# Will this change to a Trainium2 kernel pass its check?

The kernel runs 3 model parts in a row (unet, mamba780, pythia1b) on the 8 cores of one Trainium2 chip. It is written with Tile and Bass and kept as a source tree under src/, which a build step joins into one file. The check builds it, runs it in the instruction-level simulator with the race detector on, and compares the outputs with a reference. The source before the change passes.

## The change

~~~diff
--- a/src/mamba/rows.py
+++ b/src/mamba/rows.py
@@ -51,7 +51,6 @@
     (eng.copy if WHO[x] == "a" else eng.tensor_copy)(dst, bank[:]).then_inc(copied(k, x)[0], 1)
 def partial_send(k, j):
     k.pool.wait_ge(k.sem("mg.r24"), 64)
-    k.pool.wait_ge(k.sem("pa.ac"), 1)
     for x in range(3 * j, 3 * j + 3):
         k.pool.wait_ge(*copied(k, x))
     src = k.sb["pb"][:, j] if j < 2 else k.sb["pb2"][:]
--- a/src/schedule.py
+++ b/src/schedule.py
@@ -27,7 +27,7 @@
     after_gather(k, 0, k.act)
     stream.issue_by(k.act, k.sem("w.mo"), mamba.output_loads(k))
     prep.dmas(k)
-    warm(k, 22, k.ps[7])
+    warm(k, 27, k.ps[7])
     conv.convolve1(k)
     after_gather(k, 0, k.sp)
     stream.issue(k, unet.L_C2, unet.taps(k, 2, TAPS) + q[:1])
@@ -36,7 +36,7 @@
     stream.issue(k, unet.L_K, key[:1] + q[1:] + key[1:])
     stream.issue_by(k.act, k.sem("w.v"), unet.value(k))
     stream.issue_by(k.act, k.sem("w.o"), unet.out(k))
-    warm(k, 20, k.ps[0])
+    warm(k, 25, k.ps[0])
     conv.convolve2(k)
     after_sends(k, 1, k.pool)
     stream.issue_by(k.pool, k.sem("w.qkv"), pythia.attention(k, "q"))
@@ -49,7 +49,7 @@
     stream.issue_by(k.pool, k.sem("w.qkv"), pythia.attention(k, "v"))
     prep.columns(k, k.ps[7])
     prep.diagonals(k)
-    warm(k, 18, k.ps[5])
+    warm(k, 24, k.ps[5])
     attention.run(k, p_prep.dmas)
     conv.send(k, 3, "gB")
     prep.gains(k)
@@ -148,7 +148,7 @@
 def pythia_layer(k):
     b = k.ps
     k.sp.wait_ge(k.sem("mo.xp"), 1)
-    k.sp.wait_ge(k.sem("mo.l"), 64)
+    k.sp.wait_ge(k.sem("mg.r24"), 64)
     stream.issue(k, pythia.L_PO, pythia.out(k) + pythia.down(k, 1))
     m_output.sum24(k, b[6])
     rows.partial_pe(k, 5, b[1], (k.sem("mg.t"), 3))
@@ -174,6 +174,7 @@
     k.pe.wait_ge(*rows.copied(k, 5))
     p_attention.scores(k, b[3], b[1])
     p_attention.softmax(k, b[1])
+    k.pool.wait_ge(*stream.loaded(k, pythia.L_DN1))
     for j in range(3):
         rows.partial_send(k, j)
     ffn.up(k, b[0], range(0, 4))
@@ -203,6 +204,7 @@
     for n in range(5):
         k.pool.wait_ge(k.sem(f"agl{n}"), PIECES)
     k.pool.wait_ge(k.sem("mg.l"), 16 * 6)
+    k.pool.wait_ge(k.sem("mo.l"), 64)
     k.pool.wait_ge(k.sem("mr.l"), 16 * 3)
     sends_done(k, 4)
 def store(k, out, dram):
~~~

## Review

The diff removes a wait on pa.ac in partial_send of src/mamba/rows.py, adds pool waits for L_DN1 and for mo.l, and changes sp's wait before the L_PO stream to mg.r24. What do the hunks around lines 145 to 210 of src/schedule.py place before and after those waits on sp and pool?

~~~text
$ cat -n src/schedule.py | sed -n '140,219p'
140	    gate.turn(k, 0, b[2])
141	    rows.copy(k, 2, b[4])
142	    rows.squares_send(k)
143	    rows.partial_pe(k, 3, b[0], (k.sem("mo.x"), 4))
144	    rows.copy(k, 3, b[0])
145	    load_table(k, SQRT)
146	    rows.partial_pe(k, 4, b[3], (k.sem("mg.out"), 3))
147	    rows.copy(k, 4, b[3])
148	def pythia_layer(k):
149	    b = k.ps
150	    k.sp.wait_ge(k.sem("mo.xp"), 1)
151	    k.sp.wait_ge(k.sem("mo.l"), 64)
152	    stream.issue(k, pythia.L_PO, pythia.out(k) + pythia.down(k, 1))
153	    m_output.sum24(k, b[6])
154	    rows.partial_pe(k, 5, b[1], (k.sem("mg.t"), 3))
155	    rows.copy(k, 5, b[1])
156	    p_norm.mean(k, b[6][:, 312:336])
157	    rows.partial_pe(k, 6, b[2], (k.sem("mg.t"), 4))
158	    rows.copy(k, 6, b[2])
159	    rows.squares_scale(k)
160	    p_norm.variance(k, b[6][:, 336:360])
161	    load_table(k, EXP)
162	    rows.partial_pe(k, 7, b[7], rows.copied(k, 0))
163	    rows.partial_pe(k, 8, b[5], rows.copied(k, 1))
164	    p_norm.affine(k, 0, "ha")
165	    p_norm.affine(k, 1, "hm")
166	    p_output.begin(k)
167	    k.pe.wait_ge(*rows.copied(k, 2))
168	    for i, out in enumerate((b[4][:, 0:48], b[4][:, 48:96], b[6][:, 0:48])):
169	        p_qkv.project(k, i, out)
170	    rows.copy(k, 7, b[7])
171	    rows.copy(k, 8, b[5])
172	    k.pe.wait_ge(*rows.copied(k, 3))
173	    p_qkv.finish(k, b[4][:, 0:96], b[6][:, 0:48], b[0])
174	    k.pe.wait_ge(*rows.copied(k, 5))
175	    p_attention.scores(k, b[3], b[1])
176	    p_attention.softmax(k, b[1])
177	    for j in range(3):
178	        rows.partial_send(k, j)
179	    ffn.up(k, b[0], range(0, 4))
180	    k.pe.wait_ge(k.sem("pq.dv"), 3)
181	    p_attention.turn(k, b[3], b[4])
182	    p_attention.mix(k, b[6])
183	    ffn.up(k, b[0], range(4, 8))
184	    load_table(k, GELU)
185	    ffn.gelu(k, b[0])
186	    p_output.partial(k, b[1])
187	    p_output.send(k, b[1])
188	    on_rank0_wait(k, "un.rows", GAIN, "y0.ok")
189	def last_rows(k, y1):
190	    b = k.ps
191	    rows.finish(k, 0, b[2], rows.copied(k, 8))
192	    rows.send(k, y1[0], 0)
193	    rows.finish(k, 1, b[5])
194	    rows.send(k, y1[1], 1)
195	    rows.finish(k, 2, b[7])
196	    p_output.reduce_dve(k)
197	    rows.send(k, y1[2], 2)
198	    p_output.rows(k, b[0])
199	    for j in range(3):
200	        k.pool.wait_ge(k.sem(f"mo.own{j}"), 48)
201	        on_rank0_wait(k, f"mo.rows{j}", GAIN, f"y1.{j}")
202	    k.pool.wait_ge(k.sem("po.y"), 16)
203	    for n in range(5):
204	        k.pool.wait_ge(k.sem(f"agl{n}"), PIECES)
205	    k.pool.wait_ge(k.sem("mg.l"), 16 * 6)
206	    k.pool.wait_ge(k.sem("mr.l"), 16 * 3)
207	    sends_done(k, 4)
208	def store(k, out, dram):
209	    with k.tc.If(k.rank(k.sp) == 0):
210	        k.nc.sync.dma_start(out=out, in_=dram)
211	def run(k):
212	    arena.place(k, unet.PLAN)
213	    arena.place(k, mamba.PLAN)
214	    arena.place(k, pythia.PLAN)
215	    arena.banks(k)
216	    y0 = k.nc.dram_tensor("y0_rows", [512, 1280], BF)
217	    y1 = [k.nc.dram_tensor(f"y1_rows{j}", [128, 1536], BF) for j in range(3)]
218	    with arena.section(k, "unet"):
219	        unet_layer(k)
~~~

Lines 148 to 178 show sp waiting for mo.xp and mo.l before stream.issue of L_PO, and rows.partial_send, whose waits are on pool, after p_attention.softmax in program order. Hazards in view: the L_PO loads may overwrite tiles, partial_send loses pa.ac, and a new wait for L_DN1 stands ahead of the sends. Where in src are mo.l, mg.r24, pa.ac, mo.xp and L_DN1 incremented, waited or defined?

~~~text
$ grep -rnE 'mo\.l"|mg\.r24|pa\.ac|mo\.xp|L_DN1|L_PO|L_DN\b|def loaded|w\.mo"' src
src/mamba/output.py:10:    turn(k, [(dst, s["yT"][:, ch, 384 - LAST : 384]) for ch, dst in enumerate(rows)]).then_inc(k.sem("mo.xp"), 1)
src/mamba/output.py:12:    a.wait_ge(k.sem("mo.xp"), 1)
src/mamba/output.py:22:    turn(k, zip(columns(turned, 12, LAST), columns(x[:], 12))).then_inc(k.sem("mo.xp"), 1)
src/mamba/output.py:23:    a.wait_ge(k.sem("mo.xp"), 2)
src/mamba/output.py:27:    pe.wait_ge(k.sem("w.mo"), 16 * 3)
src/mamba/output.py:36:    here, sent = k.sem("mg.r24"), k.sem("mo.l")
src/mamba/output.py:45:    pe.wait_ge(k.sem("mg.r24"), 64)
src/mamba/output.py:51:    v.wait_ge(k.sem("mg.r24"), 64)
src/mamba/rows.py:53:    k.pool.wait_ge(k.sem("mg.r24"), 64)
src/mamba/rows.py:54:    k.pool.wait_ge(k.sem("pa.ac"), 1)
src/pythia/output.py:6:from src.pythia.plan import L_DN0, L_DN1, L_PO
src/pythia/output.py:16:    pe.wait_ge(ring(k, L_PO), TURN * (L_PO // RING + 1))
src/pythia/output.py:21:    for load in (L_DN0, L_DN1):
src/pythia/plan.py:20:L_VP, L_UP0, L_UP1, L_DN0, L_PO, L_DN1 = range(MAMBA_LOADS, MAMBA_LOADS + 6)
src/pythia/attention.py:27:    a.activation(s["pe1"][:, 0 : PAST + 1], bank[0:TOK, 0 : PAST + 1], ACT.Exp, bias=mx[:, 0:1], accum_out=mx[:, 1:2]).then_inc(k.sem("pa.ac"), 1)
src/pythia/attention.py:28:    v.wait_ge(k.sem("pa.ac"), 1)
src/pythia/attention.py:36:    pe.wait_ge(k.sem("pa.ac"), 1)
src/schedule.py:28:    stream.issue_by(k.act, k.sem("w.mo"), mamba.output_loads(k))
src/schedule.py:150:    k.sp.wait_ge(k.sem("mo.xp"), 1)
src/schedule.py:151:    k.sp.wait_ge(k.sem("mo.l"), 64)
src/schedule.py:152:    stream.issue(k, pythia.L_PO, pythia.out(k) + pythia.down(k, 1))
src/schedule.py:225:        k.sp.wait_ge(*stream.loaded(k, pythia.L_DN1))
src/common/stream.py:5:def loaded(k, i):
~~~

The grep gives src/mamba/output.py line 36 as the naming of mo.l and mg.r24, and src/pythia/attention.py line 27 as the increment of pa.ac. Three questions remain: does mo.l differ from mg.r24, which tiles are read or written by the 24-part exchange, and who increments mo.xp in src/mamba/output.py?

~~~text
$ cat -n src/mamba/output.py | sed -n '1,65p'
1	from src.common.exchange import to_all
2	from src.common.kernel import ALU, AXIS, BF
3	from src.common.roots import by_act
4	from src.common.turn import columns, turn
5	from src.mamba.config import EPS, INNER, LAST
6	def residual_rows(k, bank_a, bank_b):
7	    s, a = k.sb, k.act
8	    wide, fold, x = bank_a[:].bitcast(BF), bank_b[:].bitcast(BF), s["xrow"]
9	    rows = columns(wide[0:LAST], 8) + columns(fold[0:LAST], 2)
10	    turn(k, [(dst, s["yT"][:, ch, 384 - LAST : 384]) for ch, dst in enumerate(rows)]).then_inc(k.sem("mo.xp"), 1)
11	    by = x[:, 0:1280].rearrange("p (r q) -> p r q", q=160)
12	    a.wait_ge(k.sem("mo.xp"), 1)
13	    a.copy(by[:, :, 0:128], wide[0:LAST, 0:1024].rearrange("p (r q) -> p r q", q=128))
14	    for h in range(2):
15	        a.copy(by[:, :, 128 + h : 160 : 2], fold[0:LAST, 128 * h : 128 * h + 128].rearrange("p (r c) -> p r c", r=8)).then_inc(k.sem("mo.x"), 1)
16	    a.wait_ge(k.sem("mo.x"), 2)
17	    a.copy(x[:, 1280:1536], x[:, 0:256]).then_inc(k.sem("mo.x"), 1)
18	def residual_turn(k, bank):
19	    s, pe, a, x = k.sb, k.pe, k.act, k.sb["xrow"]
20	    turned = bank[:].bitcast(BF)[:, 0 : 12 * LAST]
21	    pe.wait_ge(k.sem("mo.x"), 3)
22	    turn(k, zip(columns(turned, 12, LAST), columns(x[:], 12))).then_inc(k.sem("mo.xp"), 1)
23	    a.wait_ge(k.sem("mo.xp"), 2)
24	    a.copy(s["xres"][:].rearrange("p c t -> p (c t)"), turned).then_inc(k.sem("mo.x"), 1)
25	def partial24(k, bank):
26	    s, pe, a, p = k.sb, k.pe, k.act, k.pool
27	    pe.wait_ge(k.sem("w.mo"), 16 * 3)
28	    pe.wait_ge(k.sem("mg.t"), 1)
29	    for m in range(3):
30	        for n in range(3):
31	            mm = pe.matmul(bank[32 * n : 32 * n + 32, :], s["gT24"][:, m], s["wor"][:, m, 512 * n : 512 * n + 512], start=(m == 0), stop=(m == 2),
32	                           tile_position=(0, 32 * n))
33	    mm.then_inc(k.sem("mo.pe24"), 1)
34	    a.wait_ge(k.sem("mo.pe24"), 1)
35	    a.copy(s["p24"][:], bank[0:96, :]).then_inc(k.sem("mo.p24"), 1)
36	    here, sent = k.sem("mg.r24"), k.sem("mo.l")
37	    p.wait_ge(k.sem("mg.sq"), 1)
38	    to_all(k, s["ssg24"][:].unsqueeze(2), s["ssq"][128 - LAST : 128, 2:3], "R p i -> S p R i", here, sent)
39	    p.wait_ge(k.sem("mo.p24"), 1)
40	    for n in range(3):
41	        to_all(k, s["r24"][:, :, 512 * n : 512 * n + 512], s["p24"][32 * n : 32 * n + LAST, :], "R (h a) c -> S (R a) h c", here, sent, h=2)
42	def sum24(k, bank):
43	    s, pe, v, dv = k.sb, k.pe, k.dve, k.sem("mo.dv24")
44	    bank_s = bank[:, 12 * LAST : 13 * LAST]
45	    pe.wait_ge(k.sem("mg.r24"), 64)
46	    for ch in range(12):
47	        for h in range(2):
48	            mm = pe.matmul(bank[:, LAST * ch : LAST * ch + LAST], s["r24"][:, h, 128 * ch : 128 * ch + 128], s["pick"][0:96, 32 + 24 * h : 56 + 24 * h],
49	                           start=(h == 0), stop=(h == 1))
50	    mm.then_inc(k.sem("mo.pe24"), 1)
51	    v.wait_ge(k.sem("mg.r24"), 64)
52	    v.tensor_reduce(s["rs24"][:], s["ssg24"][:], AXIS.X, ALU.add).then_inc(dv, 1)
53	    v.wait_ge(dv, 1)
54	    v.tensor_scalar(s["dgs"][:], s["eye"][0:LAST, 0:LAST], s["rs24"][:], None, ALU.mult).then_inc(dv, 1)
55	    pe.wait_ge(dv, 2)
56	    pe.matmul(bank_s, s["ones_f"][0:LAST, :], s["dgs"][:]).then_inc(k.sem("mo.pe24"), 1)
57	    v.wait_ge(k.sem("mo.pe24"), 3)
58	    v.tensor_scalar(s["rsb"][:], bank_s, 1.0 / INNER, EPS, ALU.mult, ALU.add).then_inc(dv, 1)
59	    by_act(k, s["rsb"][:], dv, 3, k.sem("mo.rs"), 1)
60	    v.wait_ge(dv, 4)
61	    y = bank[:, 0 : 12 * LAST].rearrange("p (c t) -> p c t", t=LAST)
62	    v.tensor_tensor(s["xf"][:], y, s["rsb"][:].unsqueeze(1).to_broadcast([128, 12, LAST]), ALU.mult).then_inc(dv, 1)
63	    v.wait_ge(dv, 5)
64	    v.wait_ge(k.sem("mo.x"), 4)
65	    v.tensor_tensor(s["xT"][:, 0:12], s["xf"][:], s["xres"][:], ALU.add).then_inc(dv, 1)
~~~

The diff also removes pa.ac from partial_send in src/mamba/rows.py. Which tiles does partial_send read and write, who fills them, and which destination on the other cores does it write?

~~~text
$ cat -n src/mamba/rows.py | sed -n '1,80p'
1	from src.common.exchange import deal, to_rank0
2	from src.common.kernel import ALU, AXIS
3	from src.common.roots import by_pool
4	from src.mamba.config import CH, EPS, INNER, ROWS
5	BLOCKS = (2, 1, 0)
6	WHO = "ddadaaaaa"
7	def residual(k):
8	    s, p = k.sb, k.pool
9	    p.wait_ge(k.sem("un.y"), 4)
10	    deal(k, s["rx"][:, :, 0:1280], s["xt"][:, 0:3], "R (S a) i c -> S a i (R c)", k.sem("mr.x"), k.sem("mg.l"))
11	def repeat(k):
12	    k.pool.wait_ge(k.sem("mr.x"), 16)
13	    k.pool.tensor_copy(k.sb["rx"][:, :, 1280:CH], k.sb["rx"][:, :, 0:256]).then_inc(k.sem("mr.dup"), 1)
14	def spread(k, j, bank, *waits):
15	    s, i = k.sb, BLOCKS[j]
16	    for wait in ((k.sem("mr.dup"), 1), *waits):
17	        k.pe.wait_ge(*wait)
18	    for n in range(3):
19	        mm = k.pe.matmul(bank[32 * n : 32 * n + 32, :], s["eye_bf"][0:ROWS, 0:32], s["rx"][:, i, 512 * n : 512 * n + 512], tile_position=(0, 32 * n))
20	    mm.then_inc(k.sem("mr.sp"), 1)
21	    k.act.wait_ge(k.sem("mr.sp"), j + 1)
22	    k.act.copy(s["rxs"][:, i], bank[0:96, :]).then_inc(k.sem("mr.rx"), 1)
23	def squares_begin(k):
24	    k.pool.memset(k.sb["ssr"][:], 1.0)
25	def squares_send(k):
26	    k.pool.wait_ge(k.sem("mg.sq"), 3)
27	    for n in range(3):
28	        deal(k, k.sb["ssr"][32 * n : 32 * n + ROWS], k.sb["ssq"][:], "R (S a) i -> S a R i", k.sem("mr.s"), k.sem("mg.l"))
29	def squares_scale(k):
30	    v, dv, rs = k.dve, k.sem("mr.dv"), k.sb["rs"][:]
31	    v.wait_ge(k.sem("mr.s"), 48)
32	    v.tensor_reduce(rs, k.sb["ssr"][:].rearrange("p r i -> p i r"), AXIS.X, ALU.add).then_inc(dv, 1)
33	    v.wait_ge(dv, 1)
34	    v.tensor_scalar(rs, rs, 1.0 / INNER, EPS, ALU.mult, ALU.add).then_inc(dv, 1)
35	    k.pool.wait_ge(dv, 2)
36	    by_pool(k, rs).then_inc(k.sem("mr.pool"), 1)
37	def copied(k, x):
38	    return k.sem(f"mr.e{WHO[x]}"), WHO[: x + 1].count(WHO[x])
39	def partial_pe(k, x, bank, *waits):
40	    s, pe, i, n = k.sb, k.pe, BLOCKS[x // 3], x % 3
41	    for wait in ((k.sem("mg.t"), 2 + x // 3), *waits):
42	        pe.wait_ge(*wait)
43	    for m in range(3):
44	        mm = pe.matmul(bank[:], s["gT"][:, m, 128 * i : 128 * i + 128], s["wor"][:, m, 512 * n : 512 * n + 512], start=(m == 0), stop=(m == 2))
45	    mm.then_inc(k.sem("mr.pe"), 1)
46	def copy(k, x, bank):
47	    j, n = x // 3, x % 3
48	    eng = {"a": k.act, "d": k.dve}[WHO[x]]
49	    dst = (k.sb["pb"][:, j] if j < 2 else k.sb["pb2"][:])[:, 512 * n : 512 * n + 512]
50	    eng.wait_ge(k.sem("mr.pe"), x + 1)
51	    (eng.copy if WHO[x] == "a" else eng.tensor_copy)(dst, bank[:]).then_inc(copied(k, x)[0], 1)
52	def partial_send(k, j):
53	    k.pool.wait_ge(k.sem("mg.r24"), 64)
54	    k.pool.wait_ge(k.sem("pa.ac"), 1)
55	    for x in range(3 * j, 3 * j + 3):
56	        k.pool.wait_ge(*copied(k, x))
57	    src = k.sb["pb"][:, j] if j < 2 else k.sb["pb2"][:]
58	    deal(k, k.sb["rb"][:, BLOCKS[j]], src, "R (S a) c -> S (R a) c", k.sem(f"mr.r{j}"), k.sem("mr.l"))
59	def finish(k, j, bank, *waits):
60	    s, pe, v, i = k.sb, k.pe, k.dve, BLOCKS[j]
61	    for wait in ((k.sem(f"mr.r{j}"), 16), *waits):
62	        pe.wait_ge(*wait)
63	    for n in range(3):
64	        mm = pe.matmul(bank[32 * n : 32 * n + 32, :], s["pick"][:, 0:32], s["rb"][:, i, 512 * n : 512 * n + 512], tile_position=(0, 32 * n))
65	    mm.then_inc(k.sem("mr.fin"), 1)
66	    for wait in ((k.sem("mr.fin"), j + 1), (k.sem("mr.pool"), 1), (k.sem("mr.rx"), 3)):
67	        v.wait_ge(*wait)
68	    v.scalar_tensor_tensor(s["yb"][0:96, i], bank[0:96, :], s["rs"][:, i : i + 1], s["rxs"][:, i], ALU.mult, ALU.add).then_inc(k.sem("mr.y"), 1)
69	def send(k, dram, j):
70	    out = dram.rearrange("(s a) c -> s a c", s=8)
71	    def moves(r):
72	        return [(out[r, :, 512 * n : 512 * n + 512], k.sb["yb"][32 * n : 32 * n + ROWS, BLOCKS[j]]) for n in range(3)]
73	    k.pool.wait_ge(k.sem("mr.y"), j + 1)
74	    k.act.wait_ge(k.sem("mr.y"), j + 1)
75	    for dst, src in moves(0):
76	        k.act.dma_start(out=dst, in_=src).then_inc(k.sem(f"mo.own{j}"), 16)
77	    to_rank0(k, moves, f"mo.rows{j}")
~~~

Lines 35 to 41 of src/mamba/output.py give both names: mg.r24 is passed as here and mo.l as sent, for ssg24 and r24 filled from ssq and p24. Lines 52 to 58 of src/mamba/rows.py show partial_send writing rb on the dealt cores from pb and pb2. Which lines of src place p24, ssq, r24, rb, pb and pb2, and where?

~~~text
$ grep -rnE '"(p24|ssq|r24|rb|pb|pb2|ssg24|ring|pe1|rx|wor|xrow|yT)"|RING|PLAN = |def (place|section|banks|to_all|deal|to_rank0|sends_done)|^ +return .*ring' src
src/mamba/proj.py:5:    y, w = k.sb["yT"], k.sb["wub"]
src/mamba/proj.py:10:    y, w = k.sb["yT"], k.sb["wdt"]
src/mamba/proj.py:16:    whole(k, bank[:, 0:384], lambda ch: k.sb["wub"][:, ch, U + at : U + at + 128], lambda ch: k.sb["yT"][:, ch], k.sem("mj.pe"))
src/mamba/proj.py:18:    y, w = k.sb["yT"], k.sb["wz"]
src/mamba/norm.py:8:    y, sq = k.sb["yT"], k.sb["sq"]
src/mamba/output.py:8:    wide, fold, x = bank_a[:].bitcast(BF), bank_b[:].bitcast(BF), s["xrow"]
src/mamba/output.py:10:    turn(k, [(dst, s["yT"][:, ch, 384 - LAST : 384]) for ch, dst in enumerate(rows)]).then_inc(k.sem("mo.xp"), 1)
src/mamba/output.py:19:    s, pe, a, x = k.sb, k.pe, k.act, k.sb["xrow"]
src/mamba/output.py:31:            mm = pe.matmul(bank[32 * n : 32 * n + 32, :], s["gT24"][:, m], s["wor"][:, m, 512 * n : 512 * n + 512], start=(m == 0), stop=(m == 2),
src/mamba/output.py:35:    a.copy(s["p24"][:], bank[0:96, :]).then_inc(k.sem("mo.p24"), 1)
src/mamba/output.py:38:    to_all(k, s["ssg24"][:].unsqueeze(2), s["ssq"][128 - LAST : 128, 2:3], "R p i -> S p R i", here, sent)
src/mamba/output.py:41:        to_all(k, s["r24"][:, :, 512 * n : 512 * n + 512], s["p24"][32 * n : 32 * n + LAST, :], "R (h a) c -> S (R a) h c", here, sent, h=2)
src/mamba/output.py:48:            mm = pe.matmul(bank[:, LAST * ch : LAST * ch + LAST], s["r24"][:, h, 128 * ch : 128 * ch + 128], s["pick"][0:96, 32 + 24 * h : 56 + 24 * h],
src/mamba/output.py:52:    v.tensor_reduce(s["rs24"][:], s["ssg24"][:], AXIS.X, ALU.add).then_inc(dv, 1)
src/mamba/rows.py:10:    deal(k, s["rx"][:, :, 0:1280], s["xt"][:, 0:3], "R (S a) i c -> S a i (R c)", k.sem("mr.x"), k.sem("mg.l"))
src/mamba/rows.py:13:    k.pool.tensor_copy(k.sb["rx"][:, :, 1280:CH], k.sb["rx"][:, :, 0:256]).then_inc(k.sem("mr.dup"), 1)
src/mamba/rows.py:19:        mm = k.pe.matmul(bank[32 * n : 32 * n + 32, :], s["eye_bf"][0:ROWS, 0:32], s["rx"][:, i, 512 * n : 512 * n + 512], tile_position=(0, 32 * n))
src/mamba/rows.py:28:        deal(k, k.sb["ssr"][32 * n : 32 * n + ROWS], k.sb["ssq"][:], "R (S a) i -> S a R i", k.sem("mr.s"), k.sem("mg.l"))
src/mamba/rows.py:44:        mm = pe.matmul(bank[:], s["gT"][:, m, 128 * i : 128 * i + 128], s["wor"][:, m, 512 * n : 512 * n + 512], start=(m == 0), stop=(m == 2))
src/mamba/rows.py:49:    dst = (k.sb["pb"][:, j] if j < 2 else k.sb["pb2"][:])[:, 512 * n : 512 * n + 512]
src/mamba/rows.py:57:    src = k.sb["pb"][:, j] if j < 2 else k.sb["pb2"][:]
src/mamba/rows.py:58:    deal(k, k.sb["rb"][:, BLOCKS[j]], src, "R (S a) c -> S (R a) c", k.sem(f"mr.r{j}"), k.sem("mr.l"))
src/mamba/rows.py:64:        mm = pe.matmul(bank[32 * n : 32 * n + 32, :], s["pick"][:, 0:32], s["rb"][:, i, 512 * n : 512 * n + 512], tile_position=(0, 32 * n))
src/mamba/gate.py:25:    a.activation(s["sqj"][:], s["mg"][:, c], ACT.Square, accum_out=s["ssq"][:, c : c + 1]).then_inc(k.sem("mg.sq"), 1)
src/mamba/plan.py:7:PLAN = pack("CONST", 4096, [("tri", (P, 128), F32), ("ones_f", (P, 128), F32), ("mask4", (P, 512), BF), ("mask_f", (P, 512), F32)])
src/mamba/plan.py:10:PLAN += pack("MO", 0, [("wor", (P, 3, CH), BF)])
src/mamba/plan.py:11:PLAN += pack("UG", 0, [("rx", (ROWS, 3, CH), BF), ("r24", (96, 2, CH), BF), ("link", (P, 384), BF), ("put2", (P, 2, 128), BF), ("pb", (P, 2, CH), BF),
src/mamba/plan.py:12:                       ("ssg24", (LAST, 8), F32), ("ssr", (96, 8, 3), F32)])
src/mamba/plan.py:14:PLAN += pack("UG", 15360, [("p24", (96, 512), BF)])
src/mamba/plan.py:15:PLAN += pack("MA", 7680, [("rb", (P, 3, CH), BF)])
src/mamba/plan.py:20:PLAN += pack("UA", 2560, [("xrow", (LAST, CH), BF), ("xres", (P, 12, LAST), BF)])
src/mamba/plan.py:28:    ("tot", (P, 18), F32), ("er", (P, 18), F32), ("de", (P, 18), F32), ("et", (P, 18), F32), ("ssq", (P, 3), F32),
src/mamba/plan.py:30:PLAN += pack("UG", 12288, [("pb2", (P, CH), BF)])
src/mamba/plan.py:53:    return [(k.sb["wor"][:, m], by[:, m]) for m in range(3)]
src/mamba/prep.py:3:from src.common.stream import RING, TURN, ring
src/mamba/prep.py:60:        v.wait_ge(ring(k, i), TURN * (i // RING + 1))
src/pythia/output.py:3:from src.common.stream import RING, TURN, ring
src/pythia/output.py:16:    pe.wait_ge(ring(k, L_PO), TURN * (L_PO // RING + 1))
src/pythia/output.py:22:        pe.wait_ge(ring(k, load), TURN * (load // RING + 1))
src/pythia/plan.py:5:PLAN = pack("PK", 0, [("kT", (P, 2, TOK, 128), BF), ("pwq", (P, CHUNKS, HEAD), BF), ("pwk", (P, CHUNKS, HEAD), BF), ("pwv", (P, CHUNKS, HEAD), BF),
(69 lines in all)
~~~

The function loaded is defined at line 5 of src/common/stream.py, and the changed pool wait uses it. How does the stream choose ring slots and on which semaphores does it wait before it issues a load?

~~~text
$ cat -n src/common/stream.py | sed -n '1,50p'
1	RING = 8
2	TURN = 48
3	def ring(k, i):
4	    return k.sem(f"w{i % RING}")
5	def loaded(k, i):
6	    return ring(k, i), TURN * (i // RING + 1)
7	def issue(k, first, loads):
8	    for i, parts in enumerate(loads, first):
9	        assert len(parts) == 3
10	        if i >= RING:
11	            k.sp.wait_ge(ring(k, i), TURN * (i // RING))
12	        for dst, src in parts:
13	            k.sp.dma_start(out=dst, in_=src).then_inc(ring(k, i), 16)
14	def issue_by(eng, sem, parts):
15	    for dst, src in parts:
16	        eng.dma_start(out=dst, in_=src).then_inc(sem, 16)
~~~

Line 20 of src/pythia/plan.py numbers the loads L_DN0, L_PO and L_DN1. Which tiles does that plan place, at which offsets, and where do the loads of L_PO and L_DN1 land?

~~~text
$ cat -n src/pythia/plan.py | sed -n '1,75p'
1	from src.common.arena import pack
2	from src.common.kernel import BF, F32, P
3	from src.mamba.plan import L_KP, LOADS as MAMBA_LOADS
4	from src.pythia.config import CHUNKS, HEAD, NROWS, OWN, TOK, UP
5	PLAN = pack("PK", 0, [("kT", (P, 2, TOK, 128), BF), ("pwq", (P, CHUNKS, HEAD), BF), ("pwk", (P, CHUNKS, HEAD), BF), ("pwv", (P, CHUNKS, HEAD), BF),
6	                      ("vp", (P, TOK, HEAD), BF)])
7	PLAN += pack("MA", 0, [("kp", (P, TOK, HEAD), BF)])
8	PLAN += pack("UW", 0, [("wup", (P, CHUNKS, 128 * UP), BF)])
9	PLAN += [("wdown", (P, UP, 2048), BF, "MW", 0), ("pwo", (P, 2, 2048), BF, "MW", 32768)]
10	PLAN += pack("SPARE", 3584, [("prow", (NROWS, 128), BF), ("pcol", (P, NROWS), F32), ("rot", (64, 64), BF)])
11	PLAN += pack("UA", 1280, [("y2row", (TOK, 2048), BF)])
12	PLAN += pack("UA", 6400, [
13	    ("xT", (P, CHUNKS, TOK), BF), ("ha", (P, CHUNKS, TOK), BF), ("hm", (P, CHUNKS, TOK), BF), ("pgain", (P, 4, CHUNKS, TOK), BF), ("pt1", (P, CHUNKS, TOK), BF),
14	    ("xf", (P, OWN, TOK), F32), ("xsq", (P, OWN, TOK), BF), ("xh", (P, OWN, TOK), BF), ("rsb", (P, TOK), F32), ("lnm", (P, TOK), F32), ("lnr", (P, TOK), F32),
15	    ("dgs", (TOK, TOK), F32), ("qk", (P, 2, 2, TOK), BF), ("vT", (P, 2, TOK), F32), ("prod", (P, 2, TOK), F32), ("sS", (P, TOK), F32),
16	    ("pe1", (TOK, 130), BF), ("pT", (P, TOK), BF), ("dg2", (TOK, 2, TOK), F32), ("rp", (P, 2, TOK), F32), ("mixT", (P, 2, TOK), BF),
17	    ("upb", (P, UP, TOK), F32), ("hid", (P, UP, TOK), BF), ("eye8", (P, 128), BF)])
18	PLAN += pack("MA", 0, [("rv", (P, 8, 2 * TOK), F32), ("po", (P, CHUNKS, TOK), F32), ("ysl", (P, 2, TOK), F32),
19	                          ("y2s", (TOK, HEAD), BF), ("smx", (TOK, 4), F32)])
20	L_VP, L_UP0, L_UP1, L_DN0, L_PO, L_DN1 = range(MAMBA_LOADS, MAMBA_LOADS + 6)
21	def _thirds(dst, src, cuts):
22	    return [(dst[:, a:b], src[:, a:b]) for a, b in zip(cuts, cuts[1:])]
23	def _rows(x):
24	    return x.rearrange("(k p) n -> p k n", p=128)
25	def early(k):
26	    past = k.ins["pythia1b_k_past"].rearrange("b o s e -> s (b o) e")
27	    return [_thirds(k.sb["kp"], past, (0, 8, 16, 24))]
28	def attention(k, names):
29	    return [(k.sb[f"pw{x}"][:], _rows(k.ins[f"pythia1b_w_{x}"])) for x in names]
30	def values(k):
31	    return [_thirds(k.sb["vp"], k.ins["pythia1b_v_past"].rearrange("b o s e -> s (b o) e"), (0, 8, 16, 24))]
32	def up(k, half):
33	    cuts = (0, 3, 6, 8) if half == 0 else (8, 11, 14, 16)
34	    return [_thirds(k.sb["wup"], _rows(k.ins["pythia1b_w_up"]), cuts)]
35	def down(k, half):
36	    cuts = (0, 2, 3, 4) if half == 0 else (4, 6, 7, 8)
37	    return [_thirds(k.sb["wdown"], _rows(k.ins["pythia1b_w_down"]), cuts)]
38	def out(k):
39	    o, w = _rows(k.ins["pythia1b_w_o"]), k.sb["pwo"]
40	    return [[(w[:, 0], o[:, 0]), (w[:, 1, 0:1024], o[:, 1, 0:1024]), (w[:, 1, 1024:2048], o[:, 1, 1024:2048])]]
~~~

Plan lines put rb at MA 7680 and kp at MA 0, and wdown and pwo in MW; stream line 11 makes a load wait for its slot's count. Open: does rb overlap kp, and which mamba tiles lie below wdown and pwo? What sizes and regions do the tiles of the mamba plan have?

~~~text
$ cat -n src/mamba/plan.py | sed -n '1,60p'
1	from concourse import bass
2	from src.common.arena import pack
3	from src.common.kernel import BF, F32, P
4	from src.mamba.config import BC, CH, CHUNKS, EXTRA, HEADS, LAST, MINE, ROWS, U, WIDTH
5	from src.unet.plan import LOADS as UNET_LOADS
6	KC = CHUNKS + EXTRA
7	PLAN = pack("CONST", 4096, [("tri", (P, 128), F32), ("ones_f", (P, 128), F32), ("mask4", (P, 512), BF), ("mask_f", (P, 512), F32)])
8	PLAN += pack("MW", 0, [("wub", (P, KC, WIDTH), BF), ("wz", (P, KC, MINE), BF), ("wdt", (P, KC, HEADS), BF)])
9	PLAN += pack("CONST", 1632, [("tri_bf", (P, 128), BF), ("dah", (P, 18), BF), ("dal", (P, 18), BF), ("gT24", (P, 3, 32), BF)])
10	PLAN += pack("MO", 0, [("wor", (P, 3, CH), BF)])
11	PLAN += pack("UG", 0, [("rx", (ROWS, 3, CH), BF), ("r24", (96, 2, CH), BF), ("link", (P, 384), BF), ("put2", (P, 2, 128), BF), ("pb", (P, 2, CH), BF),
12	                       ("ssg24", (LAST, 8), F32), ("ssr", (96, 8, 3), F32)])
13	PLAN += pack("UG", 9216, [("yb", (P, 3, 512), BF)])
14	PLAN += pack("UG", 15360, [("p24", (96, 512), BF)])
15	PLAN += pack("MA", 7680, [("rb", (P, 3, CH), BF)])
16	PLAN += pack("UA", 6400, [
17	    ("E", (P, 18, 128), BF), ("vald", (P, 3, MINE), BF), ("vald2", (P, 2, MINE), BF), ("S1", (P, MINE), BF), ("S2", (P, MINE), BF),
18	    ("ysum", (P, 2, MINE), F32)])
19	PLAN += pack("UA", 19456, [("wcol", (P, 10), BF), ("pick", (P, 80), BF)])
20	PLAN += pack("UA", 2560, [("xrow", (LAST, CH), BF), ("xres", (P, 12, LAST), BF)])
21	PLAN += pack("MA", 0, [("sq", (P, CHUNKS, 384), BF)])
22	PLAN += pack("MA", 0, [("sz", (P, 3, MINE), BF), ("mg", (P, 3, MINE), BF), ("gT", (P, 3, 384), BF), ("sqj", (P, MINE), BF)])
23	PLAN += pack("MA", 7680, [("Rb", (P, 384), F32), ("uS", (P, 5, 392), BF), ("valT", (P, 3, 384), BF), ("putT", (P, 384), BF), ("getT", (P, 384), BF)])
24	PLAN += pack("MA", 16992, [
25	    ("dg", (P, 20, 128), BF), ("dskip", (P, 3, 128), BF), ("mvrow", (17, 128), BF), ("trow", (4, 640), BF), ("brow3", (1, 18), BF),
26	    ("gcol", (P, 17), F32), ("tapc", (P, 20), F32), ("b18", (P, 18), F32), ("skc", (P, 3), F32), ("rst", (P, 3), F32),
27	    ("dx", (P, 18), F32), ("dl", (P, 18), F32), ("dt", (P, 18), F32), ("da", (P, 18), F32), ("na", (P, 6), F32), ("nrl", (P, 18), F32),
28	    ("tot", (P, 18), F32), ("er", (P, 18), F32), ("de", (P, 18), F32), ("et", (P, 18), F32), ("ssq", (P, 3), F32),
29	    ("rs", (96, 3), F32), ("rs24", (24, 1), F32), ("pickx", (P, 80), F32)])
30	PLAN += pack("UG", 12288, [("pb2", (P, CH), BF)])
31	PLAN += pack("MA", 16992, [("rxs", (96, 3, 512), BF)])
32	FIRST = UNET_LOADS
33	L_U, L_UX, L_BC, L_BCX, L_Z, L_ZX, L_KP = range(FIRST, FIRST + 7)
34	LOADS = FIRST + 7
35	def _rows(dst, src):
36	    by = src.rearrange("(r q) n -> r q n", q=160)
37	    return [(dst[:, 0:8], src.rearrange("(r q) n -> q r n", q=160)[0:128])] + [(dst[:, 8 + h], by[:, 128 + h : 160 : 2]) for h in range(2)]
38	def _extra(dst, src):
39	    last = src[1408:1440].rearrange("(c h) n -> c h n", h=2)
40	    return [(dst[:, 10], src[1280:1408]), (dst[0:96, 11], src[1440:1536]), (dst[0:16, 12:14], last)]
41	def loads(k):
42	    wub, w = k.sb["wub"], {x: k.ins[f"mamba780_w_{x}"] for x in "zu"}
43	    mine = w["u"][:, bass.ds(k.rank(k.sp) * MINE, MINE)]
44	    out = []
45	    for dst, src in ((wub[:, :, U:BC], mine), (wub[:, :, BC:WIDTH], w["u"][:, 3072:3328]), (k.sb["wz"], w["z"])):
46	        out += [_rows(dst, src[0:1280]), _extra(dst, src)]
47	    return out
48	def dt_loads(k):
49	    dst, src = k.sb["wdt"], k.ins["mamba780_w_dt"]
50	    return _rows(dst, src[0:1280]) + _extra(dst, src)
51	def output_loads(k):
52	    by = k.ins["mamba780_w_o"].rearrange("(m p) n -> p m n", p=128)
53	    return [(k.sb["wor"][:, m], by[:, m]) for m in range(3)]
54	def vectors(k):
55	    s, ins = k.sb, {x: k.ins[f"mamba780_{x}"] for x in ("g_a", "taps", "dt_bias", "a_log", "skip", "g_o")}
56	    g, r = ins["g_a"], s["mvrow"]
57	    by = g[0:1280].rearrange("(r q) -> r q", q=160)
58	    out = [(r[0:8, :], by[:, 0:128], False)]
59	    out += [(r[8 + h : 9 + h, :].rearrange("o (r c) -> o r c", r=8), by[:, 128 + h : 160 : 2].unsqueeze(0), True) for h in range(2)]
60	    out += [(r[10:11, :], g[1280:1408].unsqueeze(0), False), (r[11:12, 0:96], g[1440:1536].unsqueeze(0), False)]
~~~

The plans name regions MA, MW, UG, UA and PK through pack, imported from src/common/arena.py. At what base offsets do those regions lie, do any of them share bytes, and what does pack round to?

~~~text
$ cat -n src/common/arena.py | sed -n '1,70p'
1	from contextlib import contextmanager
2	from src.common.kernel import BF, F32, P
3	BASE, END = 16640, 229344
4	SIZES = dict(CONST=8192, UW=33280, UG=23040, UA=19968, MO=9216, PK=49152, MA=27648, MW=29696, YT=7680, SPARE=4832)
5	START, _at = {}, BASE
6	for _name, _size in SIZES.items():
7	    START[_name] = _at
8	    _at += _size
9	assert _at <= END and not any(x % 256 for x in START.values()), START
10	def pack(region, byte, tensors):
11	    rows = []
12	    for name, shape, dtype in tensors:
13	        size = 2 if dtype == BF else 4
14	        for n in shape[1:]:
15	            size *= n
16	        rows.append((name, shape, dtype, region, byte))
17	        byte += (size + 31) // 32 * 32
18	    assert byte <= SIZES[region], (region, name, byte)
19	    return rows
20	def place(k, plan):
21	    for name, shape, dtype, region, byte in plan:
22	        k.sb[name] = k.nc.alloc_sbuf_tensor_at(name, list(shape), dtype, offset=START[region] + byte)
23	def banks(k):
24	    for i in range(8):
25	        k.ps[i] = k.nc.alloc_psum_tensor(f"bank{i}", [P, 512], F32)
26	@contextmanager
27	def section(k, name, ready=(), engines=("pe", "act", "dve", "pool", "sp")):
28	    k.sb.touched, k.ps.touched, done = frozenset(), frozenset(), {}
29	    with k.tc.tile_critical(name=name, done=done):
30	        yield
31	        tiles = [t[:] for t in (*(k.sb[n] for n in sorted(k.sb.touched)), *(k.ps[i] for i in sorted(k.ps.touched)))]
32	        for e in engines:
33	            fin = k.sem(f"{name}.{e}")
34	            getattr(k, e).nop().then_inc(fin, 1)
35	            done[(fin, 1)] = tiles
36	        for sem, tensors in ready:
37	            done[(k.sem(sem), 1)] = [t[:] for t in tensors]
~~~

Line 58 of src/mamba/rows.py calls deal, and output.py calls to_all, both imported from src/common/exchange.py. Do these functions make a core wait for its peers before writes land, and what do their here and sent semaphores count?

~~~text
$ cat -n src/common/exchange.py | sed -n '1,70p'
1	from concourse.replica_groups import get_cc_xor_peer_info
2	from src.common.kernel import CORES
3	PIECES = 64
4	def to_all(k, dst, src, pattern, arrived, local, **sizes):
5	    return k.pool.remote_dma_broadcast_einops(dst, src, remote_sem=arrived, local_sem=local, repeat=pattern, sizes=sizes or None)
6	def deal(k, dst, src, pattern, arrived, local):
7	    return k.pool.remote_dma_broadcast_einops(dst, src, remote_sem=arrived, local_sem=local, rearrange=pattern)
8	def arrival(k, n, piece):
9	    return k.sem(f"ag{n % 2}{piece}")
10	def gather160(k, n, buf, wide, fold, cut, sem, value):
11	    width = wide.shape[1]
12	    js = width // 128
13	    local = k.sem(f"agl{n}")
14	    def straight(piece, a, b):
15	        to_all(k, buf[:, 0:8, a:b], wide[:, a:b], "R p t -> S p R t", arrival(k, n, piece), local)
16	    k.pool.wait_ge(sem, value - 1)
17	    straight("A", 0, cut)
18	    k.pool.wait_ge(sem, value)
19	    for h in range(2):
20	        to_all(k, buf[:, 8 + h, 0:width], fold[h : 32 * js : 2, :], "R (j c) t -> S (R c) (j t)", arrival(k, n, "F"), local, j=js)
21	    straight("B", cut, width)
22	def engines(rank):
23	    mask = get_cc_xor_peer_info(rank, rank).peer_dma_mask
24	    return [e for e in range(16) if mask >> e & 1]
25	GAIN = sum(len(engines(r)) for r in range(1, CORES))
26	def to_rank0(k, moves, sem):
27	    for arm in k.pool.switch_core_id(n=128):
28	        r = arm.logical % CORES
29	        if r == 0:
30	            k.pool.nop()
31	            continue
32	        peer = get_cc_xor_peer_info(arm.logical, r)
33	        assert peer.peer_dma_mask == sum(1 << e for e in engines(r))
34	        todo = moves(r)
35	        for i, (dst, src) in enumerate(todo):
36	            mask = sum(1 << e for e in engines(r)[i :: len(todo)])
37	            k.pool.remote_dma(dst, src, k.sem(sem), k.sem("p2p"), peer.peer_pid, peer.peer_routing_id, mask)
38	def on_rank0_wait(k, sem, value, ready):
39	    for arm in k.pool.switch_core_id(n=128):
40	        if arm.logical % CORES == 0:
41	            k.pool.wait_ge(k.sem(sem), value)
42	        else:
43	            k.pool.nop()
44	    k.pool.nop().then_inc(k.sem(ready), 1)
45	def sends_done(k, calls):
46	    for arm in k.pool.switch_core_id(n=128):
47	        r = arm.logical % CORES
48	        if r:
49	            k.pool.wait_ge(k.sem("p2p"), calls * len(engines(r)))
50	        else:
51	            k.pool.nop()
~~~

The arena shows separate regions, but MA 7680 puts rb (to 16896) over the tail of kp (24*256*2=12288, with HEAD 256) and over Rb, uS, valT, putT and getT. Lines 4 to 7 of exchange.py, to_all and deal, show no wait for the peers. Candidates: peers reading those tiles when partial_send lands, or yT readers when pwo lands. In what order does the schedule run kp, scan and gate work against partial24?

~~~text
$ cat -n src/schedule.py | sed -n '64,143p'
64	    output.own_rows(k, y0)
65	    k.sp.wait_ge(k.sem("mj.pe"), 8)
66	    stream.issue(k, pythia.L_DN0, pythia.down(k, 0))
67	def mamba_layer(k, y0):
68	    b = k.ps
69	    k.pe.wait_ge(k.sem("pk.ac"), 6)
70	    output.turn_rows(k)
71	    norm.squares(k)
72	    proj.first(k, (b[3], b[1], b[2]))
73	    proj.dt(k, b[0])
74	    norm.sums(k, b[7])
75	    proj.channels(k, b[4], 128)
76	    decay.steps(k, b[0])
77	    proj.channels(k, b[5], 256)
78	    decay.cumulate(k, b[0])
79	    decay.fades(k, 0, b[7])
80	    norm.spread(k, b[6])
81	    m_conv.pad(k)
82	    decay.fades(k, 1, b[0])
83	    for x in (2, 0, 1, 3, 4):
84	        m_conv.scale(k, x)
85	    decay.fades(k, 2, b[7])
86	    m_conv.taps(k, 0)
87	    decay.fades(k, 3, b[0])
88	    m_conv.taps(k, 1)
89	    decay.fades(k, 4, b[7])
90	    proj.gate(k, b[6], 2, "mn.dv", 2)
91	    gate.copy_z(k, 2, b[6])
92	    k.pool.wait_ge(k.sem("mj.pe"), 6)
93	    rows.residual(k)
94	    output.send_rows(k, y0)
95	    stream.issue_by(k.pool, k.sem("w.qkv"), pythia.attention(k, "k"))
96	    rows.repeat(k)
97	    for x in (2, 3, 4):
98	        m_conv.taps(k, x)
99	    load_table(k, SILU)
100	    for x in range(5):
101	        m_conv.activate(k, x)
102	    ssd.link(k, b[7])
103	    proj.gate(k, b[6], 1, "mg.z", 1)
104	    gate.copy_z(k, 1, b[6])
105	    ssd.turn(k)
106	    ssd.values(k)
107	    k.pe.wait_ge(k.sem("mf.ac"), 16)
108	    proj.gate(k, b[6], 0, "mg.z", 2)
109	    gate.copy_z(k, 0, b[6])
110	    gate.silu(k, 2)
111	    k.pe.wait_ge(k.sem("mf.ac"), 18)
112	    ssd.states(k, b[7], b[0])
113	    for c in (1, 0):
114	        gate.silu(k, c)
115	    ssd.inside(k, 2, b[4])
116	    rows.spread(k, 0, b[1])
117	    rows.spread(k, 1, b[2])
118	    ssd.carried(k, 2, b[7])
119	    gate.gate(k, 2, b[4])
120	    ssd.inside(k, 1, b[5])
121	    ssd.carried_pe(k, 1, b[0])
122	    ssd.inside(k, 0, b[3])
123	    rows.spread(k, 2, b[1], (k.sem("mr.rx"), 1))
124	    gate.turn(k, 2, b[6])
125	    ssd.carried_dve(k, 1, b[0])
126	    m_output.partial24(k, b[7])
127	    k.pe.wait_ge(k.sem("mg.t"), 2)
128	    k.pe.wait_ge(k.sem("ms.dv"), 13)
129	    m_output.residual_rows(k, b[4], b[6])
130	    gate.gate(k, 1, b[5])
131	    rows.partial_pe(k, 0, b[7], (k.sem("mo.p24"), 1))
132	    rows.partial_pe(k, 1, b[5], (k.sem("mg.dv"), 2))
133	    p_prep.gains(k)
134	    rows.copy(k, 0, b[7])
135	    rows.copy(k, 1, b[5])
136	    m_output.residual_turn(k, b[0])
137	    gate.turn(k, 1, b[1])
138	    gate.gate(k, 0, b[3])
139	    rows.partial_pe(k, 2, b[4], (k.sem("mo.x"), 3))
140	    gate.turn(k, 0, b[2])
141	    rows.copy(k, 2, b[4])
142	    rows.squares_send(k)
143	    rows.partial_pe(k, 3, b[0], (k.sem("mo.x"), 4))
~~~

Still open are the readers of kp and of the tiles under rb, and the tiles placed in YT and SPARE under pwo. Which lines of src use kp, valT, uS, Rb, putT, getT or L_KP, or place tiles in YT and SPARE?

~~~text
$ grep -rnE '"kp"|"valT"|"uS"|"Rb"|"putT"|"getT"|L_KP|"YT"|"SPARE"|"MW"|"link"|"put2"|"pkT"|"kT"' src
src/mamba/norm.py:35:    k.dve.tensor_copy(s["Rb"][:], bank[:, 0:384]).then_inc(k.sem("mn.dv"), 1)
src/mamba/plan.py:8:PLAN += pack("MW", 0, [("wub", (P, KC, WIDTH), BF), ("wz", (P, KC, MINE), BF), ("wdt", (P, KC, HEADS), BF)])
src/mamba/plan.py:11:PLAN += pack("UG", 0, [("rx", (ROWS, 3, CH), BF), ("r24", (96, 2, CH), BF), ("link", (P, 384), BF), ("put2", (P, 2, 128), BF), ("pb", (P, 2, CH), BF),
src/mamba/plan.py:23:PLAN += pack("MA", 7680, [("Rb", (P, 384), F32), ("uS", (P, 5, 392), BF), ("valT", (P, 3, 384), BF), ("putT", (P, 384), BF), ("getT", (P, 384), BF)])
src/mamba/plan.py:33:L_U, L_UX, L_BC, L_BCX, L_Z, L_ZX, L_KP = range(FIRST, FIRST + 7)
src/mamba/conv.py:8:    k.dve.memset(k.sb["uS"][:, :, 0:LEFT], 0.0).then_inc(k.sem("mc.dv"), 1)
src/mamba/conv.py:13:    v.tensor_tensor(k.sb["uS"][:, x, LEFT : LEFT + 384], k.ps[1 + x][:, 0:384], k.sb["Rb"][:], ALU.mult).then_inc(k.sem("mc.dv"), 1)
src/mamba/conv.py:19:        mm = pe.matmul(k.ps[1 + x][:, 0:384], s["dg"][:, 4 * TAPS[x] + j], s["uS"][:, x, at : at + 384], start=(j == 0), stop=(j == 3))
src/mamba/conv.py:23:    out = s["putT"][:] if x == 0 else s["getT"][:] if x == 1 else s["valT"][:, x - 2]
src/mamba/ssd.py:12:        mm = pe.matmul(bank[:, t], s["putT"][:, t], s["getT"][:, t])
src/mamba/ssd.py:15:    a.copy(s["link"][:], bank[:, 0:384]).then_inc(k.sem("ms.ac"), 1)
src/mamba/ssd.py:20:        v.tensor_tensor(e, e, s["link"][:, 128 * c : 128 * c + 128].unsqueeze(1).to_broadcast([128, HEADS, 128]), ALU.mult).then_inc(k.sem("ms.dv"), 1)
src/mamba/ssd.py:28:            mm = pe.transpose(dst, s["valT"][:, m, 128 * c : 128 * c + 128], eye[:])
src/mamba/ssd.py:32:        mm = pe.transpose(b5[:, 512 + 128 * c : 640 + 128 * c], s["putT"][:, 128 * c : 128 * c + 128], eye[:])
src/mamba/ssd.py:38:    a.copy(s["put2"][:].rearrange("p c n -> p (c n)"), b5[:, 512:768]).then_inc(k.sem("ms.ac"), 1)
src/mamba/ssd.py:53:        pe.matmul(bank[:, 0:MINE], s["put2"][:, c], s["vald2"][:, c]).then_inc(sp, 1)
src/mamba/ssd.py:56:    v.tensor_tensor(heads(s["Rb"][:]), heads(bank1[:, 0:MINE]), over(s["et"], 1, HEAD), ALU.mult).then_inc(dv, 1)
src/mamba/ssd.py:59:    v.tensor_tensor(s["S2"][:], s["Rb"][:], bank2[:, 0:MINE], ALU.add).then_inc(dv, 1)
src/mamba/ssd.py:64:        pe.matmul(bank[:, 128 * m : 128 * m + 128], s["valT"][:, m, 128 * c : 128 * c + 128], s["dskip"][:, m], start=(m == 0), stop=False, skip_group_check=True)
src/mamba/ssd.py:71:    k.pe.matmul(bank[:, 0:MINE], k.sb["getT"][:, 128 * c : 128 * c + 128], k.sb["S2" if c == 2 else "S1"][:]).then_inc(k.sem("ms.pe"), 1)
src/pythia/plan.py:3:from src.mamba.plan import L_KP, LOADS as MAMBA_LOADS
src/pythia/plan.py:5:PLAN = pack("PK", 0, [("kT", (P, 2, TOK, 128), BF), ("pwq", (P, CHUNKS, HEAD), BF), ("pwk", (P, CHUNKS, HEAD), BF), ("pwv", (P, CHUNKS, HEAD), BF),
src/pythia/plan.py:7:PLAN += pack("MA", 0, [("kp", (P, TOK, HEAD), BF)])
src/pythia/plan.py:9:PLAN += [("wdown", (P, UP, 2048), BF, "MW", 0), ("pwo", (P, 2, 2048), BF, "MW", 32768)]
src/pythia/plan.py:10:PLAN += pack("SPARE", 3584, [("prow", (NROWS, 128), BF), ("pcol", (P, NROWS), F32), ("rot", (64, 64), BF)])
src/pythia/plan.py:27:    return [_thirds(k.sb["kp"], past, (0, 8, 16, 24))]
src/pythia/attention.py:13:            mm = pe.matmul(bank_t[:, b : b + 1], s["kT"][:, m, b], qk[:, 0, m, b : b + 1], start=(b + m == 0), stop=(b == TOK - 1 and m == 1), skip_group_check=True)
src/pythia/prep.py:5:from src.pythia.plan import L_KP
src/pythia/prep.py:32:    pe.wait_ge(ring(k, L_KP), TURN * (L_KP // RING + 1))
src/pythia/prep.py:38:            mm = pe.transpose(bank[:, 128 * i : 128 * i + 128], s["kp"][:, b0 + i, 128 * m : 128 * m + 128], s["eye_bf"][:])
src/pythia/prep.py:42:        a.activation(s["kT"][:, m, b0 : b0 + 8].rearrange("p b s -> p (b s)"), bank, ACT.Copy, scale=SCALE).then_inc(ka, 1)
src/schedule.py:46:    stream.issue(k, pythia.L_KP, pythia.early(k))
src/unet/plan.py:55:    ("yT", (P, CHUNKS, 384), BF, "YT", 0),
~~~

The last grep shows kp read by the transposes of src/pythia/prep.py line 38, and Rb, uS, valT, putT and getT used in mamba norm, conv and ssd; schedule lines 69 to 125 place the norm, conv and ssd steps ahead of partial24 at 126. Among the plan lines it lists, only one of the pythia plan places tiles in SPARE. The body of warm and the section boundaries after schedule line 219 were not read. Does the changed kernel pass its check?

## Verdict

1. sp now issues L_PO and L_DN1 after mg.r24 instead of mo.l; partial_send loses pa.ac; pool waits for L_DN1 first and for mo.l at the end; three warm counts rise.
2. mo.l is the local semaphore of this core's four sends from p24 and ssq; the removed sp wait for 64 likely stood for their source reads being over. The loads write MW 16384 to 40960, whereas p24 lies in UG and ssq in MA. mg.r24 at 64 counts arrivals, likely with the core's own, so it still follows mo.p24 and the earlier PE reads of wub and wz (output.py 33-41). mo.xp still guards yT. The added pool wait for mo.l covers the source reads.
3. partial_send writes rb, MA 7680 to 16896, on peers. kp, MA 0 to 12288, is read by prep.py 38, and schedule 69 waits for pk.ac, likely that turn's count, before the mamba work. Rb, uS, valT, putT and getT are used before gate.gate(0), schedule 138. Peers send squares after mg.sq 3; pool waits for mr.dv 2, which follows mr.s 48, at schedule 159, ahead of partial_send. pa.ac is therefore not needed. The copied waits keep pb and pb2.
4. The L_DN1 wait needs sp, whose waits in pythia_layer ahead of that load are mo.xp, mg.r24 and earlier ring counts; none needs partial_send, so no cycle appears.
5. Open: warm's body and the section boundaries were not read; longer warming in the same banks is likely harmless. The rb overwrite weighs most, and it is closed by step 3.

Forecast: passes.

## The check

~~~text
tile_stack_unet_mamba780_pythia1b.py: 39 modules, 1864 lines
Relative error of output 0 in the simulator: 2.766e-03
Relative error of output 1 in the simulator: 4.697e-03
Relative error of output 2 in the simulator: 5.477e-03
1 passed
~~~

## What the pass rests on

The check passed, with relative errors of 2.766e-03, 4.697e-03 and 5.477e-03. It did not show which wait orders the moved sp loads. Schedule lines 126 to 129 put residual_rows after partial24, so mg.r24 does not visibly follow the yT transposes. Does the race detector accept the loads of pwo and wdown when sp waits for mg.r24 alone?

The sp wait for mo.xp guards yT. The transposes at src/mamba/output.py line 10 read yT, in region YT, directly above MW. The second half of wdown (MW 16384 to 32768) and pwo (MW 32768 to 40960) cover YT, MW 29696 to 37376. mg.r24 follows partial24 on PE but not the later transposes in residual_rows. Without mo.xp nothing read orders these transposes before the load writes, so the race detector should report sp DMA writes against PE reads of yT.

~~~diff
--- a/src/schedule.py
+++ b/src/schedule.py
@@ -147,7 +147,6 @@
     rows.copy(k, 4, b[3])
 def pythia_layer(k):
     b = k.ps
-    k.sp.wait_ge(k.sem("mo.xp"), 1)
     k.sp.wait_ge(k.sem("mg.r24"), 64)
     stream.issue(k, pythia.L_PO, pythia.out(k) + pythia.down(k, 1))
     m_output.sum24(k, b[6])
~~~

Data race: the race detector likely raises RaceCondition between the sp loads of wdown or pwo and the PE transposes reading yT in residual_rows; the build itself likely succeeds.

~~~text
tile_stack_unet_mamba780_pythia1b.py: 39 modules, 1863 lines
E   concourse.bass_interp.WorkerRaceCondition: Worker process crashed during simulation: 1 (exit code 1), 2 (exit code 1), 5 (exit code 1), 6 (exit code 1), 7 (exit code 1), 8 (exit code 1)
E   Worker 1 raised bass_rust.RaceCondition: Single-core race (core 0)
E   WRITE(timed_kernel/pwo_221) without proper synchronization with prior op READ(timed_kernel/yT_144) which is PE instruction #1134, but this WRITE is only synchronized with PE instructions through #1129. The current op is SDMA packets on HWDGE queue of SP (qSPDynamicHW) engines 0,1,2,3,4,5,6,7,8,9,10,11,12,13,14,15 (#63 on engine 0).
E   Prior Instruction I-2501 :  PE Matmult out=[dt.bfloat16@bank4_set+512:[[1024, 24], [1, 128]]] in=[dt.bfloat16@timed_kernel/eye_bf_97_set:[[128, 128], [1, 128]], dt.bfloat16@timed_kernel/yT_144_set+1896:[[3840, 128], [1, 24]]] start_tensor_calc=True stop_tensor_calc=True is_transpose=True tile_size=(128, 32) tile_position=(0, 0)  layer=timed_kernel
E   Current Instruction I-2601 :  SP DMACopy wait:S[w4]>=96 out=[dt.bfloat16@timed_kernel/pwo_221_set:[[4096, 128], [1, 2048]]] in=[dt.bfloat16@pythia1b_w_o_set:[[2048, 128], [1, 2048]]] queue=qSPDynamicHW mode=Copy oob_is_err=True cce_op=AluOpType.bypass single_packet=False ant_dge_precooked=True  update:S[w4]+=16 layer=timed_kernel
E   Prior READ AP: PhysicalAccessPattern(ap=[[3840, 128], [1, 24]], offset=1896, dtype=dt.bfloat16, dynamic_ap_info=None, memref='timed_kernel/yT_144', memsetref='timed_kernel/yT_144_set', shape_register=None, bass_ap=None)
E   Current WRITE AP: PhysicalAccessPattern(ap=[[4096, 128], [1, 2048]], offset=0, dtype=dt.bfloat16, dynamic_ap_info=None, memref='timed_kernel/pwo_221', memsetref='timed_kernel/pwo_221_set', shape_register=None, bass_ap=None)
E   Shadow view of prior READ:1756
E   Shadow view of current WRITE:1919
E   Prior Instruction Traceback:
E     File "test_sim_stack_unet_mamba780_pythia1b.py", line 1161, in test_tile_stack_unet_mamba780_pythia1b
E       _rtest()
E     File "test_sim_stack_unet_mamba780_pythia1b.py", line 867, in test_tile_stack_unet_mamba780_pythia1b
E       _ret = tile_stack_unet_mamba780_pythia1b_kernel(tc, ins, outs)
E     File "src/main.py:9, in tile_stack_unet_mamba780_pythia1b_kernel
E       schedule__run(common_kernel__Kernel(tc, ins, outs))
E     File "src/schedule.py:223, in schedule__run
E       schedule__mamba_layer(k, y0)
E     File "src/schedule.py:129, in schedule__mamba_layer
E       mamba_output__residual_rows(k, b[4], b[6])
E     File "src/mamba/output.py:10, in mamba_output__residual_rows
E       common_turn__turn(k, [(dst, s["yT"][:, ch, 384 - mamba_config__LAST : 384]) for ch, dst in enumerate(rows)]).then_inc(k.sem("mo.xp"), 1)
E     File "src/common/turn.py:5, in common_turn__turn
E       instruction = k.pe.transpose(dst, src, eye[0:n, 0:n])
E   Current Instruction Traceback:
E     File "test_sim_stack_unet_mamba780_pythia1b.py", line 1161, in test_tile_stack_unet_mamba780_pythia1b
E       _rtest()
E     File "test_sim_stack_unet_mamba780_pythia1b.py", line 867, in test_tile_stack_unet_mamba780_pythia1b
E       _ret = tile_stack_unet_mamba780_pythia1b_kernel(tc, ins, outs)
E     File "src/main.py:9, in tile_stack_unet_mamba780_pythia1b_kernel
E       schedule__run(common_kernel__Kernel(tc, ins, outs))
E     File "src/schedule.py:224, in schedule__run
E       schedule__pythia_layer(k)
E     File "src/schedule.py:151, in schedule__pythia_layer
E       common_stream__issue(k, pythia_plan__L_PO, pythia_plan__out(k) + pythia_plan__down(k, 1))
E     File "src/common/stream.py:13, in common_stream__issue
E       k.sp.dma_start(out=dst, in_=src).then_inc(common_stream__ring(k, i), 16)
E   caused by RuntimeError: in instruction I-2601: OpDebugInfo(OpDebugInfoData { op_name: None, tensorizer_id: None, filename: Some("tile_stack_unet_mamba780_pythia1b.py"), lineno: Some(186), bass_funcname: Some("common_stream__issue"), kernel_name: Some("test_tile_stack_unet_mamba780_pythia1b:timed_kernel"), 
E   (The other workers' errors are in this exception's `raised`, and on stderr.)
1 failed
~~~

## Why

In src/schedule.py the changed kernel has sp wait for mo.xp and mg.r24 before it issues the loads of pwo and the second half of wdown. pwo starts 32768 bytes past the start of MW and covers part of yT in region YT. The transposes in residual_rows (src/mamba/output.py line 10) read yT, and the last of them increments mo.xp. The changed kernel passed; with the mo.xp wait removed and mg.r24 kept, worker 1 raised RaceCondition: the write of pwo against a PE read of yT. The runs do not isolate the replaced sp wait for mo.l, the removal of pa.ac, the pool waits for L_DN1 and mo.l, or the larger warm counts.

In these runs the load of pwo over yT held with the sp wait for mo.xp and raced without it.

Read before the verdict: src/schedule.py:140-219, src/mamba/output.py:1-65, src/mamba/rows.py:1-80, src/common/stream.py:1-50, src/pythia/plan.py:1-75, src/mamba/plan.py:1-60, src/common/arena.py:1-70, src/common/exchange.py:1-70, src/schedule.py:64-143.
